# Will this change to a Trainium2 kernel pass its check?

The kernel runs 3 model parts in a row (pythia1b, helium, granmoe) on the 8 cores of one Trainium2 chip. It is written with Tile and Bass and kept as a source tree under src/, which a build step joins into one file. The check builds it, runs it in the instruction-level simulator with the race detector on, and compares the outputs with a reference. The source before the change passes.

## The change

~~~diff
--- a/src/common/banks.py
+++ b/src/common/banks.py
@@ -10,8 +10,14 @@
         self.ring = [Bank(nc, i) for i in range(8)]
         self.turn = 0
     def next(self, section):
-        bank = self.ring[self.turn % 8]
+        bank = self.ring[self.turn % len(self.ring)]
         self.turn += 1
         section.banks[bank.tensor.name] = bank
         return bank
+    def hold(self, section, n):
+        held = [self.next(section) for _ in range(n)]
+        self.ring, self.turn = [bank for bank in self.ring if bank not in held], 0
+        return held
+    def release(self, held):
+        self.ring, self.turn = self.ring + held, 0
 
--- a/src/granmoe/plan.py
+++ b/src/granmoe/plan.py
@@ -12,7 +12,7 @@
         self.angle_row = a("tail", 4992, "g_angle_row", [1, 64], BF, (0, 6))
         self.w_o = a("mlp", 36864, "g_w_o", [P, 1024], BF, (8, 10))
         self.keys = [a("hm", 3072 * j, f"g_keys{j}", [P, 24, 64], BF, (8, 9)) for j in range(3)]
-        self.v = [a("early", 20608 + 3072 * j, f"g_v{j}", [P, 24, 64], BF, (9, 10)) for j in range(3)]
+        self.v = [a("att", 5376 + 3072 * j, f"g_v{j}", [P, 24, 64], BF, (5, 10)) for j in range(3)]
         self.kt = a("early", 0, "g_kt", [P, PAIRS, KEYS], BF, (9, 10))
         self.y1 = a("small", 0, "g_y1", [P, K, ROWS], BF, (0, 11))
         self.sq = a("early", 14720, "g_sq", [P, K, ROWS], BF, (10, 10))
--- a/src/helium/config.py
+++ b/src/helium/config.py
@@ -1,6 +1,6 @@
 ROWS, K = 192, 16
 FF = [128] * 6 + [112]
-PARTS = [(0, 512), (512, 368)]
+UNITS = sum(FF)
 EPS = 1e-6
 LAST = slice(168, 192)
 
--- a/src/helium/gate.py
+++ b/src/helium/gate.py
@@ -1,46 +1,44 @@
 from src.common.names import ACT, ALU, P
 from src.common.order import wait
 from src.helium.config import FF, K, ROWS
-ORDER = [2 * r + j for j in range(2) for r in range(8)]
-def step(k, w, f, out, i):
-    nc, p, n, c = k.nc, k.he, FF[f], ORDER[i]
-    weights = w[f // 4][:, c, f % 4 * P:f % 4 * P + n]
-    return nc.tensor.matmul(out, lhsT=weights, rhs=p.h[c % 2][:, c // 2, :], start=i == 0, stop=i == K - 1)
-def products(k, s, f):
+LAST = 4
+def step(k, f, out, i):
     nc, p, n = k.nc, k.he, FF[f]
-    bank = k.banks.next(s)
-    wait(nc.tensor, bank.free)
-    outs = [bank.f[0:n, 0:ROWS], bank.f[0:n, ROWS:2 * ROWS]]
-    for w, out in zip((p.w_gate, p.w_up), outs):
-        for i in range(K):
-            inst = step(k, w, f, out, i)
-    done = k.pe.up(inst)
-    s.frees(done, p.w_gate[f // 4], p.w_up[f // 4], *p.h)
-    return (bank, bank), outs, done
-def first_products(k, s, gains):
+    j, r = divmod(i, 8)
+    for h, w in enumerate((p.w_gate, p.w_up)):
+        inst = nc.tensor.matmul(out[0:n, ROWS * h:ROWS * (h + 1)], lhsT=w[j][:, r, P * f:P * f + n], rhs=p.h[j][:, r, :], start=i + h == 0, stop=i == K - 1, skip_group_check=True)
+    return inst
+def products(k, s, gains, between):
     nc, p = k.nc, k.he
-    banks = [k.banks.next(s) for _ in range(2)]
+    banks = k.banks.hold(s, len(FF))
     wait(nc.tensor, *(bank.free for bank in banks))
-    outs = [bank.f[:, 0:ROWS] for bank in banks]
-    for i in range(K):
-        wait(nc.tensor, gains[i])
-        for w, out in zip((p.w_gate, p.w_up), outs):
-            inst = step(k, w, 0, out, i)
-    return banks, outs, k.pe.up(inst)
-def finish(k, s, f, banks, outs, done, root):
+    for i in range(K - LAST):
+        if i in between:
+            between[i](k.pe.up(inst))
+        wait(nc.tensor, gains[i], k.mark.get(("weights", i)))
+        for f, bank in enumerate(banks):
+            inst = step(k, f, bank.f, i)
+    between[K - LAST](k.pe.up(inst))
+    wait(nc.tensor, *gains[K - LAST:], k.mark["weights", K - LAST])
+    marks = []
+    for f, bank in enumerate(banks):
+        for i in range(K - LAST, K):
+            inst = step(k, f, bank.f, i)
+        marks.append(k.pe.up(inst))
+    s.frees(marks[-1], *p.w_gate, *p.w_up, *p.h)
+    k.banks.release(banks)
+    return list(zip(banks, marks))
+def finish(k, s, f, bank, done, root):
     nc, p, n = k.nc, k.he, FF[f]
     g, u = p.g[f % 2], p.u[f % 2]
     wait(nc.vector, done, root, k.mark.get(("g", f % 2)))
-    banks[0].free = k.dve.up(nc.vector.tensor_tensor(out=g[0:n], in0=outs[0], in1=p.root[0:n], op=ALU.mult))
-    wait(nc.scalar, banks[0].free)
+    m = k.dve.up(nc.vector.tensor_tensor(out=g[0:n], in0=bank.f[0:n, 0:ROWS], in1=p.root[0:n], op=ALU.mult))
+    wait(nc.scalar, m)
     b = k.act.up(nc.scalar.activation(out=g[0:n], in_=g[0:n], func=ACT.Silu))
-    banks[1].free = k.dve.up(nc.vector.tensor_tensor(out=u[0:n], in0=outs[1], in1=p.root[0:n], op=ALU.mult))
-    wait(nc.vector, b, banks[1].free)
+    bank.free = k.dve.up(nc.vector.tensor_tensor(out=u[0:n], in0=bank.f[0:n, ROWS:2 * ROWS], in1=p.root[0:n], op=ALU.mult))
+    wait(nc.vector, b, bank.free)
     there = k.dve.up(nc.vector.tensor_tensor(out=p.hid[f][0:n], in0=g[0:n], in1=u[0:n], op=ALU.mult))
     k.mark["g", f % 2] = there
     s.frees(there, p.hid[f], g, u, p.root)
     s.frees(b, g)
-def tiles(k, s, which, root):
-    for f in which:
-        finish(k, s, f, *products(k, s, f), root)
 
--- a/src/helium/load.py
+++ b/src/helium/load.py
@@ -1,14 +1,9 @@
 from src.common.names import P
-from src.helium.config import PARTS
 def tiles(ap):
     return ap.rearrange("(k p) n -> p k n", p=P)
-def gate_up(k, part):
-    first, n = PARTS[part]
-    loads = []
-    for t, name in ((k.he.w_gate[part], "helium_w_gate"), (k.he.w_up[part], "helium_w_up")):
-        src = tiles(k.ins[name][:, first:first + n])
-        loads += [(t, t[:, c:c + 8, :], src[:, c:c + 8, :]) for c in (0, 8)]
-    return loads
+def gate_up(k, j):
+    both = ((k.he.w_gate[j], "helium_w_gate"), (k.he.w_up[j], "helium_w_up"))
+    return [(t, t[:, r:r + 4, :], k.ins[name][:, :].rearrange("(r j p) n -> j p r n", j=2, p=P)[j, :, r:r + 4, :]) for r in (0, 4) for t, name in both]
 def down(k):
     p, w = k.he, k.ins["helium_w_down"]
     loads = [(p.w_down[i], p.w_down[i][:], tiles(w[256 * i:256 * i + 256, :])) for i in range(3)]
--- a/src/helium/plan.py
+++ b/src/helium/plan.py
@@ -1,20 +1,20 @@
 from src.common.names import BF, F32, P
-from src.helium.config import FF, K, PARTS, ROWS
+from src.helium.config import FF, ROWS, UNITS
 class Plan:
     def __init__(self, k):
         a = k.arena.place
-        self.w_gate = [a("early", at, f"w_gate{i}", [P, K, PARTS[i][1]], BF, (3, 8)) for i, at in enumerate((0, 32768))]
-        self.w_up = [a("early", at, f"h_w_up{i}", [P, K, PARTS[i][1]], BF, (3, 8)) for i, at in enumerate((16384, 44544))]
+        self.w_gate = [a("early", 28160 * j, f"w_gate{j}", [P, 8, UNITS], BF, (3, 8)) for j in range(2)]
+        self.w_up = [a("early", 28160 * j + 14080, f"h_w_up{j}", [P, 8, UNITS], BF, (3, 8)) for j in range(2)]
         self.w_down = [a("mlp", 8192 * (1 + i), f"h_w_down{i}", [P, 2, 2048], BF, (8, 9)) for i in range(3)]
         self.w_down.append(a("mlp", 32768, "h_w_down3", [P, 1, 2048], BF, (8, 9)))
         self.g = [a("early", 56320 + 768 * i, f"g{i}", [P, ROWS], F32, (8, 8)) for i in range(2)]
         self.u = [a("early", 57856 + 768 * i, f"u{i}", [P, ROWS], F32, (8, 8)) for i in range(2)]
         self.root = a("early", 59392, "root", [P, ROWS], F32, (8, 8))
-        self.sq = [a("att", 11520 + 1536 * i, f"sq{i}", [P, 4, ROWS], BF, (8, 8)) for i in range(2)]
-        self.acc = [a("part", 0 + 1536 * i, f"h_acc{i}", [P, 2, ROWS], F32, (8, 8)) for i in range(2)]
+        self.sq = [a("hm", 9216 + 1536 * i, f"sq{i}", [P, 4, ROWS], BF, (8, 8)) for i in range(2)]
+        self.acc = [a("small", at, f"h_acc{i}", [P, 2, ROWS], F32, (8, 8)) for i, at in enumerate((9472, 1408))]
         self.sums = a("small", 11008, "h_sums", [P, ROWS], BF, (8, 8))
         self.seen = a("small", 9472, "h_seen", [1, 16], BF, (10, 10))
-        self.h = [a("att", 5376 + 3072 * j, f"h{j}", [P, 8, ROWS], BF, (8, 8)) for j in range(2)]
+        self.h = [a("part", 3072 * j, f"h{j}", [P, 8, ROWS], BF, (8, 8)) for j in range(2)]
         self.hid = [a("hid", 384 * f, f"h_hid{f}", [P, ROWS], BF, (8, 9)) for f in range(len(FF))]
         self.part = [a("part", 6144 + 3072 * j, f"h_part{j}", [P, 8, ROWS], BF, (9, 10)) for j in range(2)]
         self.recv = [a("late", 3072 * j, f"h_recv{j}", [P, 8, ROWS], BF, (9, 11)) for j in range(2)]
--- a/src/pythia1b/plan.py
+++ b/src/pythia1b/plan.py
@@ -42,7 +42,7 @@
         self.pt = [a("att", 3840, "pt_early", [P, 2, HALF], BF, (4, 4)), a("att", 13056, "pt_late", [P, 3, HALF], BF, (4, 4))]
         self.mix = [a("att", 1536, "mix_early", [P, 2, HALF], BF, (4, 10)), a("att", 4608, "mix_late", [P, 2, HALF], BF, (4, 5))]
         self.hid = [[a("hid", 3072 * (1 - h) + 384 * f, f"hid{h}{f}", [P, HALF], BF, (4, 5) if h else (6, 10)) for f in range(FF_TILES)] for h in range(2)]
-        self.part = [[a("part", 3072 * j, f"part{h}{j}", [P, 8, HALF], BF, (5, 6) if h else (10, 11)) for j in range(2)] for h in range(2)]
+        self.part = [[a("part", 3072 * j, f"part{h}{j}", [P, 8, HALF], BF, (5, 6) if h else (9, 11)) for j in range(2)] for h in range(2)]
         self.recv = [None, [a("late", 3072 * j, f"recv1{j}", [P, 8, HALF], BF, (0, 6)) for j in range(2)]]
         self.recv[0] = [a(*at, f"recv0{j}", [P, 8, HALF], BF, life) for j, (at, life) in enumerate(((("att", 2304), (7, 11)), (("mlp", 24576), (10, 11))))]
         self.y = [a("late", 6144 + 3072 * j, f"y{j}", [P, 8, HALF], BF, (0, 10)) for j in range(2)]
--- a/src/schedule.py
+++ b/src/schedule.py
@@ -51,7 +51,7 @@
 def attention_and_late_rows(k):
     p = k.py
     with Section(k) as s:
-        k.stream.run(s, helium_load.gate_up(k, 0) + granmoe_load.projections(k))
+        k.stream.run(s, helium_load.gate_up(k, 0))
         rest = scores.emit(k, s)
         up.tiles(k, s, LATE, (0,))
         project.turn_values(k, s)
@@ -68,6 +68,7 @@
         up.tiles(k, s, LATE, (6, 7))
         s.frees(k.mark["scores"], p.q, p.k)
     with Section(k) as s:
+        k.stream.run(s, granmoe_load.cache(k, "v") + granmoe_load.projections(k))
         tables.residual(k, s)
         rotation.spread(k, s)
     rotation.emit(k)
@@ -83,53 +84,56 @@
         up.tiles(k, s, EARLY, (0,))
         wait(k.nc.vector, k.mark["hid", EARLY, 0])
         fold.tile_on_dve(k, s, LATE, 0)
-        up.tiles(k, s, EARLY, (1, 2))
+        up.tiles(k, s, EARLY, (1, 2, 3))
         fold.tile_on_dve(k, s, LATE, 1)
-        up.tiles(k, s, EARLY, (3, 4))
+        up.tiles(k, s, EARLY, (4,))
     for j in range(2):
         k.x.gather_tiles(p.y[j][:], p.own[LATE][j][:])
 def helium(k):
-    p = k.py
+    nc, p = k.nc, k.py
     with Section(k) as s:
         last = [(f, *up.product(k, s, EARLY, f)) for f in (5, 6, 7)]
         up.finish(k, s, EARLY, *last[0])
-        wait(k.nc.sync, last[-1][-1])
-        k.stream.run(s, helium_load.gate_up(k, 1))
         gains = helium_norm.gains(k, s, 0)
         for one in last[1:]:
             up.finish(k, s, EARLY, *one)
-        k.nc.scalar.preload_act_table(ACT.Sqrt)
         gains += helium_norm.gains(k, s, 1)
+        nc.scalar.preload_act_table(ACT.Sqrt)
+        wait(nc.scalar, last[-1][-1])
         total = helium_norm.squares(k, s)
-        first = [gate.first_products(k, s, gains), *(gate.products(k, s, f) for f in (1, 2))]
-        rows.turn(k, s, p.own[LATE], (0, 1), p.rows[LATE], p.rows[LATE][:, :, 0])
-        root = helium_norm.root(k, s, total)
-        for f, made in enumerate(first):
-            gate.finish(k, s, f, *made, root)
-        gate.tiles(k, s, (3,), root)
-        k.stream.run(s, helium_load.down(k) + granmoe_load.output(k) + granmoe_load.cache(k, "k"))
+        roots = []
+        made = gate.products(k, s, gains, {
+            3: lambda mark: odd_weights(k, s, mark),
+            9: lambda _: rows.turn(k, s, p.own[LATE], (0, 1), p.rows[LATE], p.rows[LATE][:, :, 0]),
+            12: lambda _: roots.append(helium_norm.root(k, s, total)),
+        })
+        for f, (bank, done) in enumerate(made):
+            gate.finish(k, s, f, bank, done, roots[0])
     rows.send(k, p.late_rows, p.rows[LATE])
     with Section(k) as s:
-        gate.tiles(k, s, (4, 5, 6), root)
         keys.pad(k, s)
-        k.stream.run(s, granmoe_load.cache(k, "v"))
-    with Section(k) as s:
         down.tiles(k, s, EARLY, EVEN[:4])
         helium_down.tiles(k, s, range(8))
     k.x.scatter_parts(k.he.recv[0][:], k.he.part[0][:])
     with Section(k) as s:
         helium_down.tiles(k, s, range(8, 16))
         output.zeros(k, s)
+def odd_weights(k, s, mark):
+    wait(k.nc.sync, mark)
+    marks = k.stream.run(s, helium_load.gate_up(k, 1))
+    for half in range(2):
+        k.mark["weights", 8 + 4 * half] = marks[2 * half:2 * half + 2]
+    k.stream.run(s, helium_load.down(k) + granmoe_load.output(k) + granmoe_load.cache(k, "k"))
 def granmoe(k):
     p, he = k.py, k.he
     with Section(k) as s:
-        down.tiles(k, s, EARLY, EVEN[4:6])
+        down.tiles(k, s, EARLY, EVEN[4:5])
         helium_fold.tile(k, s, 0)
     k.x.send(k.gr.y1[:], he.own[0][:, LAST], repeat="R p t -> S p R t")
     k.x.scatter_parts(he.recv[1][:], he.part[1][:])
     with Section(k) as s:
         k.nc.scalar.preload_act_table(ACT.Sqrt)
-        down.tiles(k, s, EARLY, EVEN[6:])
+        down.tiles(k, s, EARLY, EVEN[5:])
         down.tiles(k, s, EARLY, ODD[:2])
         h, squared = granmoe_norm.rows(k, s)
         root = granmoe_norm.root(k, s, squared)
@@ -138,15 +142,15 @@
     with Section(k) as s:
         down.tiles(k, s, EARLY, ODD[2:3])
         new, _ = granmoe_project.turn(k, s, there)
+        down.tiles(k, s, EARLY, ODD[3:4])
         folded = helium_fold.tile_on_dve(k, s, 1)
-        down.tiles(k, s, EARLY, ODD[3:4])
+        down.tiles(k, s, EARLY, ODD[4:])
+        helium_fold.arrived(k, s)
+    k.x.scatter_parts(p.recv[EARLY][1][:], p.part[EARLY][1][:])
+    with Section(k) as s:
         rows.turn(k, s, he.own, (0, 1), he.rows, he.rows[:, :, :, 0], folded)
-        helium_fold.arrived(k, s)
+        folded = fold.tile(k, s, EARLY, 0)
     rows.send_tiles(k, he.rows)
-    with Section(k) as s:
-        down.tiles(k, s, EARLY, ODD[4:])
-        folded = fold.tile_on_dve(k, s, EARLY, 0)
-    k.x.scatter_parts(p.recv[EARLY][1][:], p.part[EARLY][1][:])
     with Section(k) as s:
         turned = keys.pairs(k, s, range(12))
         wait(k.nc.sync, turned[5])
@@ -168,7 +172,7 @@
 def ends(k):
     p = k.py
     with Section(k) as s:
-        warm.fill(k, s, 20)
+        warm.fill(k, s, 34)
         output.finish(k, s)
     k.nc.scalar.dma_start(out=k.outs[2][:, :], in_=k.gr.rows[:])
     rows.store(k, [ENG.SP], [(k.nc.sync, k.he.rows[:].rearrange("p t j r f -> p t (j r f)"), k.outs[1][:, :]),
~~~

## Review

The change moves tiles in the plan files, reorders gate matmuls and shifts loads between sections. In what order do the sections in the first 80 lines of src/schedule.py run before the change, and which one carries each load there?

~~~text
$ cat -n src/schedule.py | sed -n '1,80p'
1	from src.common import rows, setup, warm
2	from src.common.exchange import Exchange
3	from src.common.kernel import Kernel
4	from src.common.names import ACT, ENG
5	from src.common.order import Section, wait
6	from src.granmoe import keys, load as granmoe_load, mix as granmoe_mix, norm as granmoe_norm, output, project as granmoe_project
7	from src.granmoe import rotation, scores as granmoe_scores
8	from src.granmoe.plan import Plan as GranmoePlan
9	from src.helium import down as helium_down, fold as helium_fold, gate, load as helium_load, norm as helium_norm
10	from src.helium.config import LAST
11	from src.helium.plan import Plan as HeliumPlan
12	from src.pythia1b import down, fold, load, mix, norm, project, scores, tables, up
13	from src.pythia1b.config import EARLY, LATE
14	from src.pythia1b.plan import Plan as PythiaPlan
15	EVEN, ODD = range(0, 16, 2), range(1, 16, 2)
16	def run(tc, ins, outs):
17	    k = Kernel(tc, ins, outs)
18	    setup.place(k)
19	    k.py, k.he, k.gr = PythiaPlan(k), HeliumPlan(k), GranmoePlan(k)
20	    targets = [*k.py.recv[LATE], *k.py.recv[EARLY], *k.py.y, k.gr.y1, *k.he.recv, k.gr.recv, k.he.rows, *k.py.rows[EARLY]]
21	    with tc.manual_schedule():
22	        setup.early(k)
23	        first_loads(k)
24	        k.x = Exchange(k, [t[:] for t in targets] + [k.py.late_rows[:, :, :, :]], 17)
25	        first_rows(k)
26	        attention_and_late_rows(k)
27	        late_exchange(k)
28	        helium(k)
29	        granmoe(k)
30	        ends(k)
31	        k.x.close()
32	    k.arena.close()
33	def first_loads(k):
34	    with Section(k) as s:
35	        load.rows(k, s)
36	        k.nc.scalar.preload_act_table(ACT.Sqrt)
37	        k.stream.batch(s, k.small[5], load.angles(k) + granmoe_load.angles(k), k.nc.scalar)
38	        k.stream.batch(s, k.small[0], k.vectors[0].loads(), k.nc.sync)
39	        k.stream.batch(s, k.small[1], k.vectors[1].loads(), k.nc.sync)
40	        wait(k.nc.gpsimd, k.mark["x", 2])
41	        s.frees(k.pool.up(k.nc.gpsimd.memset(k.py.seen[:], 0.0)), k.py.seen)
42	def first_rows(k):
43	    load.own_columns(k)
44	    with Section(k) as s:
45	        for name, marks in zip(("w_k", "w_q", "w_v"), (k.stream.run(s, w) for w in load.projections(k))):
46	            for i, mark in enumerate(marks):
47	                k.mark[name, i] = mark
48	        k.stream.run(s, load.weights(k))
49	        vectors, more = norm.emit(k, s)
50	        project.emit(k, s, vectors, more)
51	def attention_and_late_rows(k):
52	    p = k.py
53	    with Section(k) as s:
54	        k.stream.run(s, helium_load.gate_up(k, 0) + granmoe_load.projections(k))
55	        rest = scores.emit(k, s)
56	        up.tiles(k, s, LATE, (0,))
57	        project.turn_values(k, s)
58	        for one in rest:
59	            scores.divide(k, s, *one)
60	        up.tiles(k, s, LATE, (1, 2))
61	        mix.turn(k, s, LATE)
62	        up.tiles(k, s, LATE, (3,))
63	        mix.values(k, s, LATE)
64	        up.tiles(k, s, LATE, (4,))
65	        mix.turn(k, s, EARLY)
66	        up.tiles(k, s, LATE, (5,))
67	        mix.values(k, s, EARLY)
68	        up.tiles(k, s, LATE, (6, 7))
69	        s.frees(k.mark["scores"], p.q, p.k)
70	    with Section(k) as s:
71	        tables.residual(k, s)
72	        rotation.spread(k, s)
73	    rotation.emit(k)
74	    with Section(k) as s:
75	        down.tiles(k, s, LATE, EVEN)
76	    k.x.scatter_parts(p.recv[LATE][0][:], p.part[LATE][0][:])
77	    with Section(k) as s:
78	        down.tiles(k, s, LATE, ODD)
79	    k.x.scatter_parts(p.recv[LATE][1][:], p.part[LATE][1][:])
80	def late_exchange(k):
~~~

These lines give the old order: the projections load at line 54 of src/schedule.py. Hazards to settle are moved v, h, sq and acc tiles, held banks, and queue order. How does src/common/order.py end a section and free tiles?

~~~text
$ cat -n src/common/order.py | sed -n '1,57p'
1	class Count:
2	    def __init__(self, tc, name):
3	        self.name, self.sem = name, tc.alloc_semaphore(name)
4	        self.n = 0
5	        self.entry = 0
6	        self.seen = {}
7	    def up(self, inst, after=None, by=1):
8	        if after is not None and after[1] > after[0].entry:
9	            inst.wait_op(after[0].sem, after[1] - after[0].entry, "sem-ge")
10	        inst.then_inc(self.sem, by)
11	        self.n += by
12	        return self, self.n
13	def flat(marks):
14	    for mark in marks:
15	        if isinstance(mark, list):
16	            yield from flat(mark)
17	        elif mark is not None:
18	            yield mark
19	def wait(engine, *marks):
20	    for mark in flat(marks):
21	        count, value = mark
22	        if value > count.entry and value > count.seen.get(engine, 0):
23	            engine.wait_ge(count.sem, value - count.entry)
24	            count.seen[engine] = value
25	class Section:
26	    def __init__(self, k):
27	        self.k, self.done, self.last, self.constants = k, {}, {}, {}
28	    def __enter__(self):
29	        for count in self.k.counts:
30	            count.entry = count.n
31	            count.seen = {}
32	        self.guard = self.k.tc.tile_critical(done=self.done)
33	        self.guard.__enter__()
34	        self.banks = {}
35	        self.k.section = self
36	        return self
37	    def frees(self, mark, *tensors):
38	        count, value = mark
39	        assert value > count.entry, "a mark from before this section"
40	        for t in tensors:
41	            before = self.last.get((t.name, count.name))
42	            self.last[t.name, count.name] = (count, max(value, before[1] if before else 0), t)
43	    def __exit__(self, *exc):
44	        if exc[0] is None:
45	            for bank in self.banks.values():
46	                for mark in flat([bank.free]):
47	                    if mark[1] > mark[0].entry:
48	                        self.frees(mark, bank.tensor)
49	            for count, value, t in self.last.values():
50	                self.done.setdefault((count.sem, value - count.entry), []).append(t[:])
51	            for count in self.k.counts:
52	                if count.n > count.entry:
53	                    self.done.setdefault((count.sem, count.n - count.entry), [])
54	            if self.done:
55	                self.done[next(iter(self.done))].extend(t[:] for t in self.constants.values())
56	            self.k.section = None
57	        return self.guard.__exit__(*exc)
~~~

How does src/common/stream.py choose queues and semaphores, and what does run return and wait for?

~~~text
$ cat -n src/common/stream.py | sed -n '1,23p'
1	from src.common.order import Count, wait
2	LANES = 8
3	class Stream:
4	    def __init__(self, k):
5	        self.nc = k.nc
6	        self.lanes = [Count(k.tc, f"lane{i}") for i in range(LANES)]
7	        self.last = [None] * LANES
8	        self.turn = 0
9	    def load(self, s, tensor, dst, src, queue=None):
10	        i = self.turn % LANES
11	        self.turn += 1
12	        queue = queue or self.nc.sync
13	        wait(queue, self.last[i])
14	        self.last[i] = self.lanes[i].up(queue.dma_start(out=dst, in_=src), by=16)
15	        s.frees(self.last[i], tensor)
16	        return self.last[i]
17	    def batch(self, s, count, loads, queue):
18	        for _, dst, src in loads:
19	            mark = count.up(queue.dma_start(out=dst, in_=src), by=16)
20	        s.frees(mark, *(tensor for tensor, _, _ in loads))
21	        return mark
22	    def run(self, s, loads):
23	        return [self.load(s, tensor, dst, src) for tensor, dst, src in loads]
~~~

How does src/common/arena.py place tiles by offset and by the pair of numbers that seems to be a life, and does it order tiles that share bytes?

~~~text
$ cat -n src/common/arena.py | sed -n '1,38p'
1	from concourse import mybir
2	from src.common.names import BF, F32
3	REGIONS = {
4	    "const": 2752,
5	    "late": 12288,
6	    "small": 12064,
7	    "mlp": 73728,
8	    "early": 61504,
9	    "hm": 12352,
10	    "att": 14592,
11	    "hid": 6144,
12	    "part": 12288,
13	    "tail": 5120,
14	}
15	class Arena:
16	    def __init__(self, nc):
17	        self.nc = nc
18	        self.base, at = (nc.sbuf_base + 31) // 32 * 32, 0
19	        self.guard = nc.sbuf_tensor("arena", [128, sum(REGIONS.values())], mybir.dt.uint8)
20	        self.guard.__enter__()
21	        self.start = {}
22	        for name, size in REGIONS.items():
23	            self.start[name] = at
24	            at += size
25	        self.placed = []
26	    def close(self):
27	        self.guard.__exit__(None, None, None)
28	    def place(self, region, at, name, shape, dtype, phases):
29	        size = {BF: 2, F32: 4}[dtype]
30	        for n in shape[1:]:
31	            size *= n
32	        assert at % 32 == 0 and at + size <= REGIONS[region], (name, at, size, REGIONS[region])
33	        lo = self.start[region] + at
34	        for other, a, b, life in self.placed:
35	            if lo < b and a < lo + size:
36	                assert phases[0] > life[1] or life[0] > phases[1], f"{name} {phases} meets {other} {life}"
37	        self.placed.append((name, lo, lo + size, phases))
38	        return self.nc.alloc_sbuf_tensor_at(name, shape, dtype, offset=self.base + lo)
~~~

Arena.place asserts that tiles sharing bytes have disjoint lives, but the lives are declared by hand; Section.__exit__ fills the done dict, which __enter__ handed to tile_critical, with final counts and freed tiles. Which page of docs/ says what a critical section with done= waits for when it begins and what a later section must wait for?

~~~text
$ grep -rnE 'done=|tile_critical' docs
(library or docs, not printed)
~~~

The search pointed to docs/trainium-docs/programming-models/02-tile.md lines 118 to 160, where the done= form of a section is described. What memory order does Tile then supply across sections, and for which tensors?

~~~text
$ cat -n docs/trainium-docs/programming-models/02-tile.md | sed -n '116,168p'
(library or docs, not printed)
~~~

The page said that with done=, earlier work on a tensor comes before a body's use of it, and later dependent code follows the value listed for the tile; at the edges this also holds for aliases, two tensors that alloc_sbuf_tensor_at put on the same bytes under different names. The kernel orders the body's instructions among themselves. Which pythia1b tiles lie in att, hm, part, mlp and small beside the moved tiles, with which lives?

~~~text
$ cat -n src/pythia1b/plan.py | sed -n '1,53p'
1	from src.common.names import BF, F32, P
2	from src.pythia1b.config import FF_TILES, HALF, K, Q, ROWS
3	class Plan:
4	    def __init__(self, k):
5	        a = k.arena.place
6	        self.w_k = a("early", 0, "w_k", [P, K, 256], BF, (0, 2))
7	        self.w_q = a("early", 8192, "w_q", [P, K, 256], BF, (0, 2))
8	        self.w_v = a("early", 16384, "w_v", [P, K, 256], BF, (0, 2))
9	        self.x = [a("early", 24576 + 4096 * i, f"x{i}", [P, 2048], BF, (0, 1)) for i in range(3)]
10	        self.xt = a("early", 36864, "xt", [P, K, ROWS], BF, (1, 2))
11	        self.ha = a("early", 49152, "ha", [P, K, ROWS + 2], BF, (1, 2))
12	        self.hm = a("hm", 0, "hm", [P, K, ROWS + 2], BF, (1, 6))
13	        self.w_o = a("mlp", 0, "w_o", [P, 2, 2048], BF, (0, 10))
14	        self.w_up = [a("mlp", 8192 * (1 + i), f"w_up{i}", [P, 4, 1024], BF, (0, 6)) for i in range(4)]
15	        self.w_down = [a("mlp", 8192 * (5 + i), f"w_down{i}", [P, 2, 2048], BF, (0, 10)) for i in range(4)]
16	        self.stats = a("att", 14208, "stats", [P, 2, 4, 6], F32, (1, 2))
17	        self.sums = a("att", 14400, "sums", [P, 2], F32, (1, 2))
18	        self.junk = a("att", 5376, "junk", [P, 2048], BF, (1, 1))
19	        self.mv = a("att", 14496, "mv", [P, 2, 3], F32, (1, 2))
20	        self.var = a("att", 14528, "var", [P, 2, 2], F32, (1, 2))
21	        self.split = a("att", 14560, "split", [P, 2, 2, 3], BF, (1, 2))
22	        self.mean = a("part", 6144, "mean_bc", [P, ROWS], F32, (2, 8))
23	        self.root = a("part", 7680, "root_bc", [P, ROWS], F32, (2, 8))
24	        self.tmp = [a("part", 9216 + 1536 * i, f"tmp{i}", [P, ROWS], F32, (2, 2)) for i in range(2)]
25	        self.pre = [a("part", 9216 + 768 * i, f"pre{i}", [P, HALF], F32, (3, 8)) for i in range(4)]
26	        self.folded = a("const", 1632, "folded", [P, 14, 2], F32, (2, 6))
27	        self.up_bias = a("const", 1760, "up_bias", [P, FF_TILES, 2], F32, (2, 6))
28	        self.soft = a("const", 1536, "soft", [Q, 4, 4], F32, (3, 4))
29	        self.bias = a("const", 1600, "bias_od", [P, 2], F32, (0, 11))
30	        self.xc = a("att", 2304, "xc", [P, 3, 256], BF, (1, 6))
31	        self.angle_rows = a("att", 1536, "angle_rows", [Q, 2, P], BF, (0, 1))
32	        self.angles = a("part", 2048, "angles", [Q, 4, 4, 32], BF, (0, 2))
33	        self.xct = a("att", 0, "xct", [P, 2, ROWS], BF, (0, 11))
34	        self.cos = a("att", 3840, "cos", [64, ROWS], BF, (0, 2))
35	        self.sin = a("att", 4608, "sin", [64, ROWS], BF, (0, 2))
36	        self.k = a("att", 5376, "k", [P, 2, ROWS], BF, (2, 4))
37	        self.q = a("att", 6912, "q", [P, 2, ROWS], BF, (2, 4))
38	        self.v = a("att", 8448, "v", [P, 3, 256], BF, (2, 4))
39	        self.vt = a("part", 0, "vt", [P, 2, ROWS], BF, (2, 4))
40	        self.turn = a("att", 9984, "turn", [64, 2, ROWS], F32, (2, 2))
41	        self.p = [a("att", 9984 + 768 * i, f"p{i}", [Q, ROWS], BF, (3, 4)) for i in range(4)]
42	        self.pt = [a("att", 3840, "pt_early", [P, 2, HALF], BF, (4, 4)), a("att", 13056, "pt_late", [P, 3, HALF], BF, (4, 4))]
43	        self.mix = [a("att", 1536, "mix_early", [P, 2, HALF], BF, (4, 10)), a("att", 4608, "mix_late", [P, 2, HALF], BF, (4, 5))]
44	        self.hid = [[a("hid", 3072 * (1 - h) + 384 * f, f"hid{h}{f}", [P, HALF], BF, (4, 5) if h else (6, 10)) for f in range(FF_TILES)] for h in range(2)]
45	        self.part = [[a("part", 3072 * j, f"part{h}{j}", [P, 8, HALF], BF, (5, 6) if h else (10, 11)) for j in range(2)] for h in range(2)]
46	        self.recv = [None, [a("late", 3072 * j, f"recv1{j}", [P, 8, HALF], BF, (0, 6)) for j in range(2)]]
47	        self.recv[0] = [a(*at, f"recv0{j}", [P, 8, HALF], BF, life) for j, (at, life) in enumerate(((("att", 2304), (7, 11)), (("mlp", 24576), (10, 11))))]
48	        self.y = [a("late", 6144 + 3072 * j, f"y{j}", [P, 8, HALF], BF, (0, 10)) for j in range(2)]
49	        self.own = [[a("small", 6144 + 768 * (1 - h) + 384 * j, f"own{h}{j}", [P, HALF], BF, (5, 11)) for j in range(2)] for h in range(2)]
50	        self.seen = a("const", 1824, "seen", [1, 16], BF, (0, 1))
51	        self.acc = [a("early", 29824, "acc0", [P, 4, HALF], F32, (10, 10)), a("early", 56320, "acc1", [P, 4, HALF], F32, (6, 6))]
52	        self.rows = [[a("mlp", 16384 + 4096 * j, f"rows0{j}", [Q, 2, 8, P], BF, (10, 11)) for j in range(2)], a("small", 8448, "rows1", [Q, 2, 1, 256], BF, (6, 11))]
53	        self.late_rows = k.nc.dram_tensor("late_rows", [Q, 2, 8, 256], BF)
~~~

In pythia1b/plan.py, hm fills the hm region with life 1 to 6, pre and mean sit in part from 6144, and mix_late lies at att 4608. The hm readers are a hazard for sq and the keys. Which engines write sq, h and h_acc in src/helium/norm.py, and what do gains, squares and root wait for and return, given that the scalar queue waits for the last product before squares?

~~~text
$ cat -n src/helium/norm.py | sed -n '1,33p'
1	from src.common import rms, setup
2	from src.common.names import ACT, ALU
3	from src.common.order import wait
4	from src.helium.config import EPS, K, ROWS
5	def gains(k, s, j):
6	    nc, p = k.nc, k.he
7	    marks = [k.dve.up(nc.vector.tensor_scalar_mul(p.h[j][:, r, :], k.py.y[j][:, r, :], k.col("helium_g_m", 2 * r + j))) for r in range(8)]
8	    s.frees(marks[-1], k.py.y[j])
9	    return marks
10	def squares(k, s):
11	    nc, p = k.nc, k.he
12	    read, total = [None, None], None
13	    for c in range(4):
14	        j, r = divmod(4 * c, 8)
15	        sq, acc = p.sq[c % 2], p.acc[min(c, 1)]
16	        wait(nc.scalar, read[c % 2])
17	        there = k.act.up(nc.scalar.activation(out=sq[:], in_=k.py.y[j][:, r:r + 4, :], func=ACT.Square))
18	        s.frees(there, k.py.y[j])
19	        wait(nc.vector, there, total)
20	        read[c % 2] = total = k.dve.up(nc.vector.tensor_tensor(out=acc[:], in0=sq[:, 0:2, :], in1=sq[:, 2:4, :], op=ALU.add))
21	        if c:
22	            total = k.dve.up(nc.vector.tensor_tensor(out=p.acc[0][:], in0=p.acc[0][:], in1=acc[:], op=ALU.add), after=total)
23	    total = k.dve.up(nc.vector.tensor_tensor(out=p.sums[:], in0=p.acc[0][:, 0, :], in1=p.acc[0][:, 1, :], op=ALU.add), after=total)
24	    s.frees(total, *p.sq, *p.acc)
25	    return total
26	def root(k, s, total):
27	    p = k.he
28	    bank = k.banks.next(s)
29	    done = rms.add_squares(k, bank.f[:, 0:ROWS], [p.sums[:]], True, True, bank.free, total)
30	    s.frees(done, p.sums)
31	    there = rms.inverse_root(k, bank, done, bank.f[:, 0:ROWS], p.root[:], 128 * K, setup.eps_column(k, EPS), ACT.Silu)
32	    s.frees(there, p.root)
33	    return there
~~~

In src/helium/norm.py scalar writes sq and vector writes acc after the scalar mark, so the wait on scalar guards sq. The new v cache overwrites attention tiles earlier. In src/pythia1b/scores.py, do the frees of q, k and p cover their last readers?

~~~text
$ cat -n src/pythia1b/scores.py | sed -n '1,29p'
1	from src.common import softmax
2	from src.common.order import wait
3	from src.pythia1b.config import HEAD_TILES, Q
4	def tile(k, s, i):
5	    nc, p = k.nc, k.py
6	    keys = 192 if i < 2 else 384
7	    bank = k.banks.next(s)
8	    out = bank.f[0:Q, 0:keys]
9	    wait(nc.tensor, bank.free)
10	    for m in range(HEAD_TILES):
11	        nc.tensor.matmul(out, lhsT=p.q[:, m, i * Q:(i + 1) * Q], rhs=p.k[:, m, 0:keys], start=m == 0, stop=False, skip_group_check=True)
12	    done = k.pe.up(nc.tensor.matmul(bank.f[0:Q, i * Q:keys], lhsT=k.use(k.ident)[0:Q, 0:Q], rhs=k.mask[:, 0:keys - i * Q], start=False, stop=True, skip_group_check=True))
13	    return bank, done, out, p.p[i][:, 0:keys], p.soft[:, i, :]
14	def powers(k, made):
15	    bank, done, out, p, soft = made
16	    return softmax.powers(k, bank, done, out, p, soft), p, soft
17	def divide(k, s, i, *powers_):
18	    k.mark["p", i] = there = softmax.divide(k, *powers_)
19	    s.frees(there, k.py.p[i], k.py.soft)
20	def emit(k, s):
21	    made = {i: tile(k, s, i) for i in (2, 3, 0, 1)}
22	    k.mark["scores"] = made[1][1]
23	    s.frees(made[1][1], k.mask)
24	    late = [(i, *powers(k, made[i])) for i in (2, 3)]
25	    early = []
26	    for i in range(2):
27	        divide(k, s, *late[i])
28	        early.append((i, *powers(k, made[i])))
29	    return early
~~~

In src/pythia1b/mix.py, which marks free p, pt, v and mix, and do they cover the last reader on each engine?

~~~text
$ cat -n src/pythia1b/mix.py | sed -n '1,31p'
1	from src.common import evacuate, matmul, transpose
2	from src.common.names import P
3	from src.pythia1b.config import HALF, HEAD_TILES, LATE, Q, key_tiles
4	def turn(k, s, half):
5	    nc, p = k.nc, k.py
6	    bank = k.banks.next(s)
7	    pairs = []
8	    for h in range(2):
9	        for j, n in key_tiles(half):
10	            at = (3 * h + j) * Q
11	            pairs.append((bank.b[0:n, at:at + Q], p.p[2 * half + h][:, P * j:P * j + n]))
12	    done = transpose.into(k, bank, pairs, Q, k.mark["p", 2 * half], k.mark["p", 2 * half + 1])
13	    src = bank.b[:, 0:6 * Q].rearrange("p (h j q) -> p j h q", h=2, j=3)
14	    dst = p.pt[half][:].rearrange("p j (h q) -> p j h q", h=2)
15	    if half == LATE:
16	        there = evacuate.copy(k, nc.vector, bank, done, dst, src)
17	    else:
18	        for j, n in key_tiles(half):
19	            there = evacuate.copy(k, nc.vector, bank, done, dst[0:n, j], src[0:n, j])
20	    s.frees(done, p.p[2 * half], p.p[2 * half + 1])
21	    k.mark["pt", half] = there
22	def values(k, s, half):
23	    nc, p = k.nc, k.py
24	    for m in range(HEAD_TILES):
25	        bank = k.banks.next(s)
26	        pairs = [(p.v[0:n, j, m * P:(m + 1) * P], p.pt[half][0:n, j, :]) for j, n in key_tiles(half)]
27	        done = matmul.group(k, bank, bank.f[:, 0:HALF], pairs, k.mark["pt", half], k.mark["values"])
28	        there = evacuate.copy(k, nc.scalar, bank, done, p.mix[half][:, m, :], bank.f[:, 0:HALF])
29	    k.mark["mix", half] = there
30	    s.frees(there, p.mix[half])
31	    s.frees(done, p.v, p.pt[half])
~~~

Line 69 of src/schedule.py frees q and k at the PE mark of the last score tile, and mix.py frees p, pt and v at the marks of their last PE readers. A new hazard is the up half of a bank, whose first matmul has start False. What do docs/ say that start=True clears in PSUM?

~~~text
$ grep -rnE 'start=True|start=False|has_written|skip_group_check|zero region' docs/trainium-docs
(library or docs, not printed)
~~~

docs/trainium-docs/memories/02-psum.md answers that start=True clears the bits of the whole bank on the written quadrants, so the first up matmul overwrites there. In src/pythia1b/up.py, is the mark that product returns taken on PE after its last read of hm and w_up?

~~~text
$ cat -n src/pythia1b/up.py | sed -n '1,30p'
1	from src.common import matmul
2	from src.common.names import ACT, ALU, P
3	from src.common.order import wait
4	from src.pythia1b import norm
5	from src.pythia1b.config import HALF, K, LATE, columns
6	def product(k, s, half, f):
7	    p = k.py
8	    bank = k.banks.next(s)
9	    first = columns(half).start
10	    n = HALF + 2 if half == LATE else HALF
11	    pairs = [(p.w_up[c // 4][:, c % 4, f * P:(f + 1) * P], p.hm[:, c, first:first + n]) for c in range(K)]
12	    done = matmul.group(k, bank, bank.f[:, 0:n], pairs)
13	    s.frees(done, p.hm, *p.w_up)
14	    return bank, done
15	def finish(k, s, half, f, bank, done):
16	    nc, p = k.nc, k.py
17	    pre, kept, m = p.pre[f % 4], p.folded[:, 6 + f, :], None
18	    if half == LATE:
19	        wait(nc.vector, done)
20	        m = k.dve.up(nc.vector.tensor_tensor(out=kept, in0=bank.f[:, HALF:HALF + 2], in1=p.up_bias[:, f, :], op=ALU.add))
21	        s.frees(m, p.up_bias)
22	    m = norm.centre(k, bank, done, HALF, columns(half), pre, kept[:, 0:1], m, k.mark.get(("pre", f % 4)))
23	    wait(nc.scalar, m)
24	    there = k.act.up(nc.scalar.activation(out=p.hid[half][f][:], in_=pre[:], func=ACT.Gelu_apprx_tanh, bias=kept[:, 1:2], scale=1.0))
25	    k.mark["hid", half, f] = k.mark["pre", f % 4] = there
26	    s.frees(there, p.hid[half][f], pre, p.folded)
27	    s.frees(m, p.mean, p.root, p.folded)
28	def tiles(k, s, half, which):
29	    for f in which:
30	        finish(k, s, half, f, *product(k, s, half, f))
~~~

product takes its mark after the last hm and w_up matmul, so scalar and sync waits hold for PE. src/common/transpose.py, src/common/warm.py, src/granmoe/mix.py and norm.centre were not opened and stay open. Does the check of the changed kernel pass?

## Verdict

1. The change moves v, h, sq and h_acc, splits gate weights by the parity of the 128-row tile, holds seven banks and reorders loads and folds.
2. At the edges of these done= sections Tile orders work on the listed tiles, and on aliases that alloc_sbuf_tensor_at put on the same bytes under different names; the kernel orders each body's instructions among themselves.
3. Tiles that share arena bytes need disjoint lives; neighbours with overlapping lives keep apart in bytes: v covers att 5376 to 14592 above recv0; sq starts at hm 9216, where the keys end.
4. sq and the keys overwrite hm, and down loads overwrite w_up. up.product marks after its last matmul; scalar waits for that mark, sync for a later PE mark.
5. v overwrites attention tiles one section later; schedule.py frees q and k, and mix.py p, pt and v, at their last PE readers' marks.
6. In each held bank only the first gate matmul has start True; it clears that bank's bits on the written quadrants, so the up half overwrites first.
7. Weights 8 and 12 wait for the matching lane marks; on sync, odd_weights adds a wait for the PE mark after step 2 of the gate products, beside the lane waits of Stream.load.
8. Heaviest risk is hm overwritten in one body; the scalar wait closes it for sq, the sync wait for the keys. Open: transpose.py, warm.py, granmoe/mix.py and norm.centre, likely harmless.

Forecast: passes.

## The check

~~~text
tile_stack_pythia1b_helium_granmoe.py: 49 modules, 1504 lines
Relative error of output 0 in the simulator: 3.685e-03
Relative error of output 1 in the simulator: 4.546e-03
Relative error of output 2 in the simulator: 4.607e-03
1 passed
~~~

## What the pass rests on

The kernel passed with errors near 4e-03. The waits for the odd gate weights and the sync wait before those loads are the candidates. What do docs/ say of when the race detector raises RaceCondition?

~~~text
$ grep -rnE 'RaceCondition|race detector|potentially conflicting|detect_race|happens-before' docs
(library or docs, not printed)
~~~

docs/trainium-docs/memories/02-psum.md names PsumBankConflict for two engines' unordered accesses to one PSUM bank and quadrant; a general rule for RaceCondition is still sought. In lib/concourse, where is RaceCondition defined?

~~~text
$ grep -rnE 'RaceCondition|SemaphoreRace|potentially conflicting' lib/concourse
(library or docs, not printed)
~~~

lib/concourse/race_detector.pyi, line 41, holds only a stub. In odd_weights the sync wait on the PE mark holds back the loads over w_up and hm. Does the check fail without that wait, and by a data race or by another failure?

The sync wait on the PE mark in odd_weights guards w_up in mlp and hm, which up.product reads for tiles 5 to 7 in the same section body. helium_load.down and the k cache overwrite those bytes, and Tile does not order a body's own instructions against each other. Without the wait, sync issues the w_down loads beside those PE reads, so that nothing in the body orders h_w_down writes after those w_up reads. The race detector should raise RaceCondition, likely naming a w_up read on PE and a DMA write.

~~~diff
--- a/src/schedule.py
+++ b/src/schedule.py
@@ -119,7 +119,6 @@
         helium_down.tiles(k, s, range(8, 16))
         output.zeros(k, s)
 def odd_weights(k, s, mark):
-    wait(k.nc.sync, mark)
     marks = k.stream.run(s, helium_load.gate_up(k, 1))
     for half in range(2):
         k.mark["weights", 8 + 4 * half] = marks[2 * half:2 * half + 2]
~~~

The build should succeed and the run should fail by a data race: likely RaceCondition between a w_down load on the sync queue and PE reads of w_up in the same mlp bytes.

~~~text
tile_stack_pythia1b_helium_granmoe.py: 49 modules, 1503 lines
E   concourse.bass_interp.WorkerRaceCondition: Worker process crashed during simulation: 1 (exit code 1), 2 (exit code 1), 3 (exit code 1), 4 (exit code 1), 5 (exit code 1), 6 (exit code 1), 7 (exit code 1), 8 (exit code 1)
E   Worker 1 raised bass_rust.RaceCondition: Single-core race (core 0)
E   WRITE(timed_kernel/h_w_down0_198) without proper synchronization with prior op READ(timed_kernel/w_up0_113) which is PE instruction #623, but this WRITE is only synchronized with PE instructions through #622. The current op is SDMA packets on HWDGE queue of SP (qSPDynamicHW) engines 0,1,2,3,4,5,6,7,8,9,10,11,12,13,14,15 (#47 on engine 0).
E   Prior Instruction I-1561 :  PE Matmult wait:S[act]>=47 out=[dt.float32@bank1_set:[[512, 128], [1, 192]]] in=[dt.bfloat16@timed_kernel/hm_111_set:[[6176, 128], [1, 192]], dt.bfloat16@timed_kernel/w_up0_113_set+640:[[4096, 128], [1, 128]]] start_tensor_calc=True stop_tensor_calc=False tile_size=(128, 128) tile_position=(0, 0)  layer=timed_kernel
E   Current Instruction I-1711 :  SP DMACopy wait:S[pe]>=64 out=[dt.bfloat16@timed_kernel/h_w_down0_198_set:[[4096, 128], [2048, 2], [1, 2048]]] in=[dt.bfloat16@helium_w_down_set:[[2048, 128], [262144, 2], [1, 2048]]] queue=qSPDynamicHW mode=Copy oob_is_err=True cce_op=AluOpType.bypass single_packet=False ant_dge_precooked=True  update:S[lane3]+=16 layer=timed_kernel
E   Prior READ AP: PhysicalAccessPattern(ap=[[4096, 128], [1, 128]], offset=640, dtype=dt.bfloat16, dynamic_ap_info=None, memref='timed_kernel/w_up0_113', memsetref='timed_kernel/w_up0_113_set', shape_register=None, bass_ap=None)
E   Current WRITE AP: PhysicalAccessPattern(ap=[[4096, 128], [2048, 2], [1, 2048]], offset=0, dtype=dt.bfloat16, dynamic_ap_info=None, memref='timed_kernel/h_w_down0_198', memsetref='timed_kernel/h_w_down0_198_set', shape_register=None, bass_ap=None)
E   Shadow view of prior READ:721
E   Shadow view of current WRITE:1034
E   Prior Instruction Traceback:
E     File "test_sim_stack_pythia1b_helium_granmoe.py", line 1161, in test_tile_stack_pythia1b_helium_granmoe
E       _rtest()
E     File "test_sim_stack_pythia1b_helium_granmoe.py", line 867, in test_tile_stack_pythia1b_helium_granmoe
E       _ret = tile_stack_pythia1b_helium_granmoe_kernel(tc, ins, outs)
E     File "src/main.py:15, in tile_stack_pythia1b_helium_granmoe_kernel
E       schedule__run(tc, ins, outs)
E     File "src/schedule.py:28, in schedule__run
E       schedule__helium(k)
E     File "src/schedule.py:95, in schedule__helium
E       last = [(f, *pythia1b_up__product(k, s, pythia1b_config__EARLY, f)) for f in (5, 6, 7)]
E     File "src/pythia1b/up.py:12, in pythia1b_up__product
E       done = common_matmul__group(k, bank, bank.f[:, 0:n], pairs)
E     File "src/common/matmul.py:7, in common_matmul__group
E       inst = nc.tensor.matmul(out, lhsT=left, rhs=right, start=i == 0, stop=i == last)
E   Current Instruction Traceback:
E     File "test_sim_stack_pythia1b_helium_granmoe.py", line 1161, in test_tile_stack_pythia1b_helium_granmoe
E       _rtest()
E     File "test_sim_stack_pythia1b_helium_granmoe.py", line 867, in test_tile_stack_pythia1b_helium_granmoe
E       _ret = tile_stack_pythia1b_helium_granmoe_kernel(tc, ins, outs)
E     File "src/main.py:15, in tile_stack_pythia1b_helium_granmoe_kernel
E       schedule__run(tc, ins, outs)
E     File "src/schedule.py:28, in schedule__run
E       schedule__helium(k)
E     File "src/schedule.py:105, in schedule__helium
E       made = helium_gate__products(k, s, gains, {
E     File "src/helium/gate.py:17, in helium_gate__products
E       between[i](k.pe.up(inst))
E     File "src/schedule.py:106, in <lambda>
E     File "src/schedule.py:125, in schedule__odd_weights
E       k.stream.run(s, helium_load__down(k) + granmoe_load__output(k) + granmoe_load__cache(k, "k"))
...
E     File "src/common/stream.py:14, in load
E       self.last[i] = self.lanes[i].up(queue.dma_start(out=dst, in_=src), by=16)
E   caused by RuntimeError: in instruction I-1711: OpDebugInfo(OpDebugInfoData { op_name: None, tensorizer_id: None, filename: Some("tile_stack_pythia1b_helium_granmoe.py"), lineno: Some(187), bass_funcname: Some("common_stream__Stream.load"), kernel_name: Some("test_tile_stack_pythia1b_helium_granmoe:timed_kernel"), 
E   (The other workers' errors are in this exception's `raised`, and on stderr.)
1 failed
~~~

## Why

In `src/schedule.py`, `odd_weights` makes the sync queue wait for a PE mark taken after gate step 2, which follows the `up.product` matmuls for tiles 5 to 7 on PE. In the same section body, `helium_load.down` then loads `h_w_down0` over `w_up0`: both start at mlp 8192. The changed kernel passed; with only that wait removed, the run raised RaceCondition: the `h_w_down0` write on SP's queue was synchronized with PE only through #622, and the `w_up0` read is #623. The runs isolate this wait alone, not the `hm` overwrites, the moved `v`, the held banks or the weight-lane waits.

Where `h_w_down0` loads over `w_up0` in the body that reads it, a sync wait on a PE mark at or after the last of those reads stood in both passing versions, and the run without it raced.

Read before the verdict: src/schedule.py:1-80, src/common/order.py:1-57, src/common/stream.py:1-23, src/common/arena.py:1-38, docs/trainium-docs/programming-models/02-tile.md:116-168, src/pythia1b/plan.py:1-53, src/helium/norm.py:1-33, src/pythia1b/scores.py:1-29, src/pythia1b/mix.py:1-31, src/pythia1b/up.py:1-30.
